# Will this change to a Trainium2 kernel pass its check?

The kernel runs 3 model parts in a row (ditxl, bertb, codegen350) on the 8 cores of one Trainium2 chip. It is written with Tile and Bass and kept as a source tree under src/, which a build step joins into one file. The check builds it, runs it in the instruction-level simulator with the race detector on, and compares the outputs with a reference. The source before the change passes.

## The change

~~~diff
--- a/src/bertb/config.py
+++ b/src/bertb/config.py
@@ -9,5 +9,5 @@
 B_V, B_O, G_A, B_A, B_DOWN, G_M, B_M, B_Q, B_K = 0, 6, 12, 18, 24, 30, 36, 42, 44
 C_GA, C_BA, C_UP, C_DOWN, ROWS = 46, 54, 62, 66, 74
 BROWS, WQKV, WO = 18, 20, 23
-WUP, WDN = (26, 28, 29, 30), (31, 32, 33, 35)
+WUP, WDN = (24, 25, 26, 27), (28, 30, 31, 32)
 
--- a/src/bertb/heads.py
+++ b/src/bertb/heads.py
@@ -2,10 +2,11 @@
 from src.bertb import config as c
 from src.bertb import qkv
 from src.ditxl.config import NT as N
-BASE = dict(pe=4 * N + 2, max=2 * N, row=2, exp=2 * N, pv=2, mix=4)
+BASE = dict(pe=4 * N + 4, max=2 * N, row=4, exp=2 * N, pv=2, mix=4)
+O_BANKS = (6, 7)
 def run(k):
     t, s, pe = k.t, k.s, k.pe
-    a = attn.Heads(c.NT, c.E, c.AUG, c.SCALE, qkv.BANKS, (6, 7), (t.b_qT0, t.b_qT1), (t.b_kT0, t.b_kT1), t.b_vA, t.b_pT, t.b_nmax, t.b_rec, t.b_mix, BASE)
+    a = attn.Heads(c.NT, c.E, c.AUG, c.SCALE, qkv.BANKS, O_BANKS, (t.b_qT0, t.b_qT1), (t.b_kT0, t.b_kT1), t.b_vA, t.b_pT, t.b_nmax, t.b_rec, t.b_mix, BASE)
     pe.wait_ge(s.bq_act, 2)
     pe.wait_ge(s.bq_dve, 2)
     for i in range(c.NT):
@@ -14,5 +15,6 @@
             pe.wait_ge(s.bq_act, 4)
         attn.s_tile(k, a, 0, i), attn.maximum(k, a, 0, i)
     pe.wait_ge(s.up_act, 10)
+    attn.row(k, a, 0, 0)
     attn.second_half(k, a)
 
--- a/src/codegen350/config.py
+++ b/src/codegen350/config.py
@@ -5,5 +5,5 @@
 EPS = 1e-5
 PIECE = 24
 GROUP = 8
-KEYS = (27, 34, 24, 25)
+KEYS = (34, 35, 29, 33)
 
--- a/src/common/attn.py
+++ b/src/common/attn.py
@@ -15,7 +15,7 @@
     elif h == 1 and i == 0:
         pe.wait_ge(s.at_max, b["max"] + n - 1)
     elif h == 1 and i == 1:
-        pe.wait_ge(s.at_row, b["row"] + 1)
+        pe.wait_ge(s.at_row, b["row"] + 1 + (n > 4))
     elif h == 1:
         pe.wait_ge(s.at_exp, b["exp"] + i - 1)
     r = i if h == 0 else n + 1 + 2 * i
@@ -26,28 +26,42 @@
 def maximum(k, a, h, i):
     s, dve, n = k.s, k.dve, a.n
     r = i if h == 0 else n + 1 + 2 * i
-    dve.wait_ge(s.at_pe, a.b["pe"] + r + 1)
+    dve.wait_ge(s.at_pe, a.b["pe"] + seen(a, r))
     dve.reduce_max(a.nmax[:, h * n + i : h * n + i + 1], slot(k, a, r)[:, : 128 * n], axis=AX.X, negate=True).then_inc(s.at_max, 1)
-def row(k, a, h):
+def parts(a):
+    return (0, 4, a.n) if a.n > 4 else (0, 0, a.n)
+def row(k, a, h, p):
     s, pe, n, b = k.s, k.pe, a.n, a.b
     r = n if h == 0 else 3 * n + 1
-    pe.wait_ge(s.at_max, b["max"] + n * (h + 1))
-    if h == 1:
+    first, last = parts(a)[p : p + 2]
+    if p == 0 and h == 0:
+        pe.wait_ge(s.at_max, b["max"] + n - 2)
+    elif p == 0:
         pe.wait_ge(s.at_exp, b["exp"] + n - 1)
+    if first == last:
+        return
+    pe.wait_ge(s.at_max, b["max"] + n * h + last)
     ps = slot(k, a, r)
-    for i in range(n):
-        last = pe.matmul(ps[a.aug : a.aug + 1, 128 * i : 128 * i + 128], a.nmax[:, h * n + i : h * n + i + 1], k.t.ident[:], start=True, stop=True)
-    last.then_inc(s.at_pe, 1)
-def empty_row(k, a, h, engine):
+    for i in range(first, last):
+        mm = pe.matmul(ps[a.aug : a.aug + 1, 128 * i : 128 * i + 128], a.nmax[:, h * n + i : h * n + i + 1], k.t.ident[:], start=True, stop=True)
+    mm.then_inc(s.at_pe, 1)
+def empty_row(k, a, h, p, engine):
     n = a.n
     r = n if h == 0 else 3 * n + 1
-    engine.wait_ge(k.s.at_pe, a.b["pe"] + r + 1)
-    out, ps = a.qT[h][a.aug : a.aug + 1, :], slot(k, a, r)[a.aug : a.aug + 1, : 128 * n]
-    (engine.copy(out, ps) if engine is k.act else engine.tensor_copy(out, ps)).then_inc(k.s.at_row, 1)
+    first, last = (128 * x for x in parts(a)[p : p + 2])
+    if first == last:
+        return
+    engine.wait_ge(k.s.at_pe, a.b["pe"] + seen(a, r) - 1 + (p == 1))
+    out, ps = a.qT[h][a.aug : a.aug + 1, first:last], slot(k, a, r)[a.aug : a.aug + 1, first:last]
+    done = engine.copy(out, ps) if engine is k.act else engine.tensor_copy(out, ps)
+    done.then_inc(k.s.at_row, 1)
+def seen(a, r):
+    more = a.n > 4
+    return r + 1 + more * ((r >= a.n) + (r >= 3 * a.n + 1))
 def t_tile(k, a, h, i):
     s, pe, n, b = k.s, k.pe, a.n, a.b
     if i == 0:
-        pe.wait_ge(s.at_row, b["row"] + h + 1)
+        pe.wait_ge(s.at_row, b["row"] + (h + 1) * (1 + (n > 4)))
     if h == 0:
         pe.wait_ge(s.at_max, b["max"] + n + i)
     elif i == 1:
@@ -62,7 +76,7 @@
 def exp(k, a, h, i):
     s, act, n = k.s, k.act, a.n
     r = n + 2 + 2 * i if h == 0 else 3 * n + 2 + i
-    act.wait_ge(s.at_pe, a.b["pe"] + r + 1)
+    act.wait_ge(s.at_pe, a.b["pe"] + seen(a, r))
     act.activation(a.pT[:, h, i, :], slot(k, a, r)[:, : 128 * n], ACT.Exp, scale=a.scale).then_inc(s.at_exp, 1)
 def pv(k, a, h, i):
     s, pe, n = k.s, k.pe, a.n
@@ -84,8 +98,8 @@
     dve.tensor_mul(a.mix[:, :, a.e * h : a.e * h + a.e], o[:, :, : a.e], a.rec[:].to_broadcast([128, n, a.e])).then_inc(s.at_mix, 1)
 def second_half(k, a):
     n = a.n
-    row(k, a, 0)
-    empty_row(k, a, 0, k.act)
+    row(k, a, 0, 1)
+    empty_row(k, a, 0, 1, k.act)
     for i in range(n):
         s_tile(k, a, 1, i)
         maximum(k, a, 1, i)
@@ -93,15 +107,18 @@
         exp(k, a, 0, i)
         if i:
             pv(k, a, 0, i - 1)
-    row(k, a, 1)
-    empty_row(k, a, 1, k.dve)
+    row(k, a, 1, 0)
+    empty_row(k, a, 1, 0, k.dve)
     pv(k, a, 0, n - 1)
-    finish(k, a, 0)
+    row(k, a, 1, 1)
+    empty_row(k, a, 1, 1, k.dve)
     for i in range(n):
         t_tile(k, a, 1, i)
         exp(k, a, 1, i)
         if i:
             pv(k, a, 1, i - 1)
+        else:
+            finish(k, a, 0)
     pv(k, a, 1, n - 1)
     finish(k, a, 1)
 
--- a/src/common/sems.py
+++ b/src/common/sems.py
@@ -1,6 +1,6 @@
 from src.common.stream import NAMES as STREAM
 DITXL = (
-    "w_q w_v b1_pe b1_dve rows_m rows_1 rows_d co_pe co_dve md_pe md_act md_dve md_h md_ha x_m1 x_m2 sd_pe sd_dve sd_act x_st ln_nm ln_ev ln_evd ln_tp qk_pe qk_act qk_dve qv_pe qv_act qt_pe qt_act qt_dve own_pe own_dve "
+    "w_q w_v b1_pe b1_dve rows_m rows_1 rows_d co_pe co_dve md_pe md_act md_dve md_h md_ha x_m1 x_m2 sd_st sd_ag sd_act ln_nm ln_ev ln_evd ln_tp qk_pe qk_act qk_dve qv_pe qv_act qt_pe qt_act qt_dve own_pe own_dve "
     "x_mix0 x_mix1 op_pe op_dve op_act x_h2_00 x_h2_01 x_h2_02 x_h2_10 x_h2_11 x_h2_12 up_pe up_act dn_pe dn_dve "
     "x_ff_00 x_ff_01 x_ff_02 x_ff_10 x_ff_11 x_ff_12 rd_pe rd_dve "
     "ro_pe ro_act x_y0_0 x_y0_1"
@@ -11,5 +11,5 @@
 CODEGEN350 = (
     "rows_c cr_pe cr_dve ck_pe ck_act ck_dve x_hand_c cl_pe cl_dve cl_act cq_pe cq_dve cq_act cs_pe cs_dve cs_act cf_pe cf_act cf_dve x_part x_out"
 ).split()
-NAMES = ["su_pool", "su_fix", "enda", "got0", "end", "got1", "late_q", "late_f", "late_v", "sent", "sent_ff", "sent0", "own0", "sent1", "own1", "at_pe", "at_max", "at_row", "at_exp", "at_pv", "at_mix", *DITXL, *BERTB, *CODEGEN350, *STREAM]
+NAMES = ["su_pool", "su_fix", "enda", "got0", "end", "got1", "end2", "late_q", "late_f", "late_v", "sent", "sent_ff", "sent0", "own0", "sent1", "own1", "at_pe", "at_max", "at_row", "at_exp", "at_pv", "at_mix", *DITXL, *BERTB, *CODEGEN350, *STREAM]
 
--- a/src/ditxl/config.py
+++ b/src/ditxl/config.py
@@ -11,5 +11,5 @@
 AUG = 96
 M1, M2 = 18, 36
 B_MOD, B_O, B_DOWN, B_V, B_UP, B_Q, B_K, ROWS = 0, 36, 45, 54, 63, 68, 70, 72
-XO, WM1, X, WK, WM2, WO, WUP, WDN, LOADS = 0, 2, 4, 10, 11, 13, 15, 16, 18
+WM1, X, WK, WO, WM2, XO, WUP, WDN, LOADS = 0, 2, 8, 9, 11, 13, 15, 16, 18
 
--- a/src/ditxl/heads.py
+++ b/src/ditxl/heads.py
@@ -1,4 +1,5 @@
 from src.common import attn
+from src.common.warm import warm
 from src.ditxl import config as c
 from src.ditxl import columns, mod, qkv
 def heads(k):
@@ -11,25 +12,31 @@
     bank = a.o_banks[1]
     qkv.tokens(k)
     columns.columns(k, 4)
-    columns.second_biases(k)
     qkv.turn(k, 0)
+    qkv.empty_turn(k, k.act, 0, 0), qkv.empty_turn(k, k.dve, 1, 0)
+    qkv.turn(k, 1)
+    qkv.empty_turn(k, k.act, 0, 1), qkv.empty_turn(k, k.act, 1, 1)
+    pe.wait_ge(s.qt_dve, 1)
+    tile(0)
     pe.wait_ge(s.co_dve, 1)
     qkv.v(k, 0)
-    pe.wait_ge(s.qt_act, 1)
-    pe.wait_ge(s.qt_dve, 1)
-    tile(0)
-    qkv.turn(k, 1)
-    qkv.v(k, 1)
     pe.wait_ge(s.qt_act, 2)
     tile(1)
-    pe.wait_ge(s.qt_dve, 2)
+    pe.wait_ge(s.qt_act, 3)
     tile(2)
+    qkv.v(k, 1)
+    tile(3)
     pe.wait_ge(s.qv_act, 2)
     mod.second_sums(k, bank)
-    tile(3)
     mod.second_rest(k, bank)
+    warm(k, a.o_banks[0], 1)
     tile(4)
+    columns.second_biases(k)
     mod.second_rows(k, bank)
     tile(5)
+    warm(k, a.o_banks[0], 2)
+    attn.row(k, a, 0, 0)
+    attn.empty_row(k, a, 0, 0, k.act)
+    warm(k, a.o_banks[0], 3)
     attn.second_half(k, a)
 
--- a/src/ditxl/ln1.py
+++ b/src/ditxl/ln1.py
@@ -1,15 +1,12 @@
 from src.common.kernel import ALU, BF
-from src.common.stream import RING
 from src.ditxl import config as c
+from src.ditxl.stats import moments, rstd
 def scale(k, j):
     t, s, dve = k.t, k.s, k.dve
-    i = c.X + j
-    dve.wait_ge(k.ring[i % RING], 16 * (i // RING + 1))
-    if j == 0:
-        dve.wait_ge(s.sd_act, 2)
+    dve.wait_ge(s.sd_act, 2 * j + 2)
     if j >= 3:
         dve.wait_ge(s.ln_tp, j - 2)
-    dve.tensor_scalar(t.d_xh[:, j % 3, :], t.d_x[:, j, :], t.d_mc[:, j, 0:1], t.d_rs[:, j : j + 1], ALU.subtract, ALU.mult).then_inc(s.ln_nm, 1)
+    dve.tensor_scalar(t.d_xh[:, j % 3, :], t.d_x[:, j, :], t.d_mv[:, j, 0:1], t.d_rs[:, j : j + 1], ALU.subtract, ALU.mult).then_inc(s.ln_nm, 1)
 def turn(k, j):
     t, s, pe = k.t, k.s, k.pe
     pe.wait_ge(s.ln_nm, j + 1)
@@ -29,4 +26,17 @@
     act.copy(out[:, 8, :], slot[:, 8, :]).then_inc(s.ln_ev, 1)
     dve.wait_ge(s.ln_tp, j + 1)
     dve.tensor_copy(out[:, 4:8, :], slot[:, 4:8, :]).then_inc(s.ln_evd, 1)
+def ln1(k, first, total):
+    moments(k, 0), rstd(k, 0)
+    first()
+    moments(k, 1), rstd(k, 1)
+    for j in range(c.NT):
+        scale(k, j), turn(k, j)
+        if j + 2 < c.NT:
+            moments(k, j + 2), rstd(k, j + 2)
+        if j:
+            empty(k, j - 1)
+        if j == c.NT - 2:
+            total()
+    empty(k, c.NT - 1)
 
--- a/src/ditxl/load.py
+++ b/src/ditxl/load.py
@@ -25,20 +25,19 @@
 ROW_DMAS = 8
 def first(k):
     t, g = k.t, lambda n: k.ins["ditxl_" + n]
-    x, xr = g("x").rearrange("(p j) d -> p j d", j=c.NT), g("x").rearrange("(h r l) d -> r h l d", h=2, r=8)
-    wm, one = g("w_mod"), 128 * c.M1
-    issue_by_rank(k, c.XO, 2, lambda r: [(t.d_xo[c.L * h : c.L * (h + 1), :], xr[r, h]) for h in range(2)])
+    x, wm, one = g("x").rearrange("(p j) d -> p j d", j=c.NT), g("w_mod"), 128 * c.M1
     issue(k, c.WM1, [(t.d_wm1[:], wm[0:128, :one]), (t.d_wm1b[:], wm[128:144, :one])])
     issue(k, c.X, [(t.d_x[:, j, :], x[:, j, :]) for j in range(c.NT)])
     issue(k, c.WK, [(t.d_wqkv[:, 1], g("w_k").rearrange("(k p) n -> p k n", p=128))])
 def second(k):
     t, g = k.t, lambda n: k.ins["ditxl_" + n]
     kp = lambda w: w.rearrange("(k p) n -> p k n", p=128)
-    wm, one = g("w_mod"), 128 * c.M1
+    wm, one, wo, wdn = g("w_mod"), 128 * c.M1, kp(g("w_o")), g("w_down")
+    xr = g("x").rearrange("(h r l) d -> r h l d", h=2, r=8)
+    issue(k, c.WO, [(t.d_wo[:, :5, :], wo[:, :5, :]), (t.d_wo[:, 5:, :], wo[:, 5:, :])])
     k.sp.wait_ge(k.s.md_h, 6)
     k.sp.wait_ge(k.s.md_ha, 3)
     issue(k, c.WM2, [(t.d_wm2[:], wm[0:128, one:]), (t.d_wm2b[:], wm[128:144, one:])])
-    wo, wdn = kp(g("w_o")), g("w_down")
-    issue(k, c.WO, [(t.d_wo[:, :5, :], wo[:, :5, :]), (t.d_wo[:, 5:, :], wo[:, 5:, :]), (t.d_wup[:], kp(g("w_up"))),
-                    (t.d_wdn[:, :4, :], kp(wdn[0:512, :])), (t.d_wdn[:64, 4, :], wdn[512:576, :])])
+    issue_by_rank(k, c.XO, 2, lambda r: [(t.d_xo[c.L * h : c.L * (h + 1), :], xr[r, h]) for h in range(2)])
+    issue(k, c.WUP, [(t.d_wup[:], kp(g("w_up"))), (t.d_wdn[:, :4, :], kp(wdn[0:512, :])), (t.d_wdn[:64, 4, :], wdn[512:576, :])])
 
--- a/src/ditxl/own.py
+++ b/src/ditxl/own.py
@@ -1,8 +1,11 @@
 from src.common.kernel import ALU, BF
+from src.common.stream import RING
 from src.ditxl import config as c
 def own_rows(k, bank):
     t, s, pe, dve = k.t, k.s, k.pe, k.dve
     pe.wait_ge(s.at_exp, 2 * c.NT)
+    for i in (c.XO, c.XO + 1):
+        pe.wait_ge(k.ring[i % RING], 16 * (i // RING + 1))
     ps = k.bank(bank, dt=BF)[:, : c.KC * 2 * c.L].rearrange("p (f h l) -> p f h l", h=2, l=c.L)
     for f in range(c.KC):
         last = pe.transpose(ps[:, f].rearrange("p h l -> p (h l)"), t.d_xo[:, 128 * f : 128 * f + 128], t.ident[: 2 * c.L, : 2 * c.L])
--- a/src/ditxl/plan.py
+++ b/src/ditxl/plan.py
@@ -13,8 +13,7 @@
         ("d_sh1", col, F32, "ln1", "qkv"), ("d_sc1", col, F32, "ln1", "qkv"),
         ("d_m2", [128, M2], F32, "qkv", "attn"), ("d_m2r", [M2, 128], F32, "qkv", "attn"),
         ("d_mod", [128, 4, KC], F32, "attn", "nout"), ("d_mbo", col, F32, "attn", "oproj"), ("d_mbd", col, F32, "attn", "nout"),
-        ("d_st", [2 * L, 3, 6], F32, "ln1", "ln1"), ("d_mv", [2 * L, 2], F32, "ln1", "ln1"), ("d_sr", [2, 2 * L], F32, "ln1", "ln1"),
-        ("d_sra", [2, 2, 8, L], F32, "load", "ln1"), ("d_mc", [128, NT, 2], F32, "ln1", "ln1"), ("d_rs", [128, NT], F32, "ln1", "ln1"),
+        ("d_st", [128, NT, 3, 6], F32, "ln1", "ln1"), ("d_mv", [128, NT, 2], F32, "ln1", "ln1"), ("d_rs", [128, NT], F32, "ln1", "ln1"),
         ("d_nmax", [128, 2 * NT], BF, "attn", "attn"), ("d_rec", [128, NT, 1], F32, "attn", "attn"),
     )
 def early(at):
--- a/src/ditxl/qkv.py
+++ b/src/ditxl/qkv.py
@@ -41,26 +41,27 @@
     act.wait_ge(s.qv_pe, u + 1)
     act.copy(t.d_vA[:, 3 * u : 3 * u + 3, :, : c.E], ps[:, :432].rearrange("p (i h e) -> p i h e", i=3, h=2)).then_inc(s.qv_act, 1)
 def turn(k, h):
-    t, s, pe, act, dve = k.t, k.s, k.pe, k.act, k.dve
+    t, s, pe = k.t, k.s, k.pe
     pe.wait_ge(s.qk_act, 3)
     pe.wait_ge(s.qk_dve, 3)
-    if h == 1:
-        pe.wait_ge(s.qt_act, 1)
     for i in range(2):
+        if (h, i) == (1, 1):
+            pe.wait_ge(s.qt_act, 1)
         ps = k.bank(TURN_BANK[h][i], 2)
         for n in range(c.NT):
             at = 144 * i + c.E * h
             last = pe.matmul(ps[: c.E, 128 * n : 128 * n + 128], t.d_qk[:, n, at : at + c.E], t.ident[:], start=True, stop=True)
         last.then_inc(s.qt_pe, 1)
-    q, kk = (t.d_qT0, t.d_qT1)[h], (t.d_kT0, t.d_kT1)[h]
-    col = lambda at: t.d_cols[: c.E, at + h : at + h + 1]
-    act.wait_ge(s.co_dve, 1)
-    act.wait_ge(s.su_fix, FIXED)
-    act.wait_ge(s.qt_pe, 2 * h + 1)
-    act.activation(q[: c.E, :], k.bank(TURN_BANK[h][0], 2)[: c.E, : c.T], ACT.Identity, bias=col(c.B_Q)).then_inc(s.qt_act, 1)
-    if h == 0:
-        dve.wait_ge(s.su_fix, FIXED)
-        dve.wait_ge(s.co_dve, 1)
-    dve.wait_ge(s.qt_pe, 2 * h + 2)
-    dve.tensor_scalar(kk[: c.E, :], k.bank(TURN_BANK[h][1], 2)[: c.E, : c.T], col(c.B_K), None, ALU.add).then_inc(s.qt_dve, 1)
+def empty_turn(k, engine, i, h):
+    t, s = k.t, k.s
+    out = ((t.d_qT0, t.d_qT1), (t.d_kT0, t.d_kT1))[i][h][: c.E, :]
+    at = (c.B_Q, c.B_K)[i] + h
+    ps, bias = k.bank(TURN_BANK[h][i], 2)[: c.E, : c.T], t.d_cols[: c.E, at : at + 1]
+    engine.wait_ge(s.co_dve, 1)
+    engine.wait_ge(s.su_fix, FIXED)
+    engine.wait_ge(s.qt_pe, 2 * h + i + 1)
+    if engine is k.act:
+        engine.activation(out, ps, ACT.Identity, bias=bias).then_inc(s.qt_act, 1)
+    else:
+        engine.tensor_scalar(out, ps, bias, None, ALU.add).then_inc(s.qt_dve, 1)
 
--- a/src/ditxl/stats.py
+++ b/src/ditxl/stats.py
@@ -1,39 +1,22 @@
-from src.common import exchange
 from src.common.kernel import ACT
 from src.common.setup import IDENT
 from src.common.stream import RING
 from src.ditxl import config as c
-def own(k, bank):
-    t, s, pe, dve = k.t, k.s, k.pe, k.dve
-    for i in (c.XO, c.XO + 1):
-        dve.wait_ge(k.ring[i % RING], 16 * (i // RING + 1))
+def moments(k, j):
+    t, s, dve = k.t, k.s, k.dve
+    i = c.X + j
+    dve.wait_ge(k.ring[i % RING], 16 * (i // RING + 1))
     for b in range(3):
-        last = dve.bn_stats(t.d_st[:, b, :], t.d_xo[:, 384 * b : 384 * b + 384])
-    last.then_inc(s.sd_dve, 1)
-    dve.wait_ge(s.sd_dve, 1)
-    dve.bn_aggr(t.d_mv[:], t.d_st[:]).then_inc(s.sd_dve, 1)
-    ps = k.bank(bank)[:2, : 2 * c.L]
-    pe.wait_ge(s.su_pool, IDENT + 1)
-    pe.wait_ge(s.sd_dve, 2)
-    pe.matmul(ps, t.d_mv[:], t.ident_f[: 2 * c.L, : 2 * c.L], start=True, stop=True).then_inc(s.sd_pe, 1)
-    dve.wait_ge(s.sd_pe, 1)
-    dve.tensor_copy(t.d_sr[:], ps).then_inc(s.sd_dve, 1)
-    k.pool.wait_ge(s.sd_dve, 3)
-    exchange.gather(k, t.d_sra[:], t.d_sr[:].rearrange("p (h l) -> p h l", h=2), s.x_st, "R p h l -> S p h R l")
-def columns(k, bank):
-    t, s, pe, dve, act = k.t, k.s, k.pe, k.dve, k.act
-    rows = t.d_sra[:].rearrange("p h r (a j) -> p (h r) a j", j=c.NT)
-    ps = k.bank(bank)[:, : 2 * c.NT]
-    pe.wait_ge(s.x_st, exchange.RECV)
-    pe.wait_ge(s.sd_dve, 3)
-    for j in range(c.NT):
-        last = pe.matmul(ps[:, 2 * j : 2 * j + 2], rows[:, :, :, j], t.ident_f[:2, :2], start=True, stop=True)
-    last.then_inc(s.sd_pe, 1)
-    dve.wait_ge(s.sd_pe, 2)
-    dve.tensor_copy(t.d_mc[:].rearrange("p j s -> p (j s)"), ps).then_inc(s.sd_dve, 1)
-    act.wait_ge(s.su_pool, IDENT + 3)
-    act.wait_ge(s.sd_dve, 4)
-    act.activation(t.d_rs[:], t.d_mc[:, :, 1], ACT.Ln, bias=t.eps6[:]).then_inc(s.sd_act, 1)
-    act.wait_ge(s.sd_act, 1)
-    act.activation(t.d_rs[:], t.d_rs[:], ACT.Exp, scale=-0.5).then_inc(s.sd_act, 1)
+        dve.bn_stats(t.d_st[:, j, b, :], t.d_x[:, j, 384 * b : 384 * b + 384]).then_inc(s.sd_st, 1)
+    dve.wait_ge(s.sd_st, 3 * j + 3)
+    dve.bn_aggr(t.d_mv[:, j, :], t.d_st[:, j, :, :]).then_inc(s.sd_ag, 1)
+def rstd(k, j):
+    t, s, act = k.t, k.s, k.act
+    out = t.d_rs[:, j : j + 1]
+    if j == 0:
+        act.wait_ge(s.su_pool, IDENT + 3)
+    act.wait_ge(s.sd_ag, j + 1)
+    act.activation(out, t.d_mv[:, j, 1:2], ACT.Ln, bias=t.eps6[:]).then_inc(s.sd_act, 1)
+    act.wait_ge(s.sd_act, 2 * j + 1)
+    act.activation(out, out, ACT.Exp, scale=-0.5).then_inc(s.sd_act, 1)
 
--- a/src/plan.py
+++ b/src/plan.py
@@ -42,6 +42,7 @@
 assert FREE >= 0, FREE
 BEFORE = {"c_row", "c_cs", "c_one", "c_csc", "c_swap", "c_rot"}
 BOTH = {"c_rot4", "c_hrow", "c_first", "c_fr", "c_bdn", "c_p", "c_k0", "c_k1", "c_k2", "c_k3", "c_ya", "c_nm"}
-LAST = {n for n, *_ in C_CONSTS + C_VALUES + C_WEIGHTS + C_WQKV + C_ACTS + K0 + K1 + K2 + K3 if n not in BEFORE} | {"ident", "ones", "eps5", "b_cols", "b_y", "b_out"}
+SUM = {"c_part", "c_pr", "c_blk", "c_y", "ident"}
+LAST = {n for n, *_ in C_CONSTS + C_VALUES + C_WEIGHTS + C_WQKV + C_ACTS + K0 + K1 + K2 + K3 if n not in BEFORE | SUM} | {"c_part"} | {"ident", "ones", "eps5", "b_cols", "b_y", "b_out"}
 FIRST = {n for n, *_ in PLAN if not n.startswith("c_")} - {"b_out"} | BEFORE | BOTH
 
--- a/src/schedule.py
+++ b/src/schedule.py
@@ -8,29 +8,20 @@
 from src.codegen350 import qkv as cqkv
 from src import stream_order as stream
 from src.codegen350.load import LATE
-from src.plan import FIRST, LAST
+from src.plan import FIRST, LAST, SUM
 from src.common import exchange, setup
 from src.common.warm import warm
-from src.ditxl import columns, down, heads, ln1, load, mod, oproj, out, own, qkv, stats, up
+from src.ditxl import columns, down, heads, ln1, load, mod, oproj, out, own, qkv, up
 BF, ACT = mybir.dt.bfloat16, mybir.ActivationFunctionType
 def start(k):
     k.act.preload_act_table_set("exp_and_others")
     setup.constants(k)
     load.early(k)
     qkv.fixed(k)
-    stats.own(k, 6)
     mod.silu(k, 7)
     k.act.preload_act_table_set("natural_log_exp_and_others")
-    columns.first_biases(k, 5)
-    mod.first(k, 7)
-    warm(k, 4, 8)
-    stats.columns(k, 6)
-    for j in range(7):
-        if j < 6:
-            ln1.scale(k, j), ln1.turn(k, j)
-        if j:
-            ln1.empty(k, j - 1)
-    mod.first_total(k, 7)
+    columns.first_biases(k, 6)
+    ln1.ln1(k, lambda: mod.first(k, 7), lambda: mod.first_total(k, 7))
     mod.apply_first(k)
 def ditxl(k):
     heads.run(k)
@@ -42,8 +33,6 @@
     warm(k, 7, 5)
     oproj.project(k, 0), oproj.ln2_start(k, 0), oproj.ln2_end(k, 0), oproj.send_h2(k, 0)
     oproj.project(k, 1)
-    keys.turns(k, 0, (1, 2, 3, 6))
-    keys.turned(k, k.pe, 4)
     up.up(k, 0, 0)
     oproj.ln2_start(k, 1)
     up.up(k, 0, 1)
@@ -65,6 +54,9 @@
     bheads.run(k)
     boproj.send_mix(k, 8)
     down.down(k, 1, 0, 5)
+    k.pe.wait_ge(k.s.at_mix, 8)
+    keys.turns(k, 0, (0, 4, 5))
+    keys.turned(k, k.pe, 3)
     boproj.project(k)
     down.down(k, 1, 5, 7)
     boproj.ln_start(k)
@@ -73,10 +65,10 @@
     k.act.preload_act_table(ACT.Gelu_apprx_tanh)
     ff.up(k), ff.residual(k)
     k.act.preload_act_table_set("natural_log_exp_and_others")
-    keys.turns(k, 4, (0, 6, 7))
+    keys.turns(k, 3, (0, 6, 7))
     ff.down(k)
     rot.ranks(k), rot.masks(k)
-    keys.turned(k, k.pe, 7)
+    keys.turned(k, k.pe, 6)
     ff.ln(k)
     cqkv.hand_over(k)
     k.pe.wait_ge(k.s.bd_act, 5)
@@ -89,7 +81,9 @@
     k.pe.wait_ge(k.s.bd_act, 5)
     k.pe.wait_ge(k.s.ro_act, 2)
     k.pe.wait_ge(k.s.cr_dve, rot.COLUMNS)
-    keys.turns(k, 7, (6, 7, 3, 4, 5))
+    keys.turns(k, 6, (6, 7, 3, 4, 5))
+    keys.turned(k, k.pe, 7)
+    keys.turns(k, 11, (6,))
 def codegen350(k):
     bout.rows(k)
     keys.turned(k, k.pe, 12)
@@ -101,7 +95,7 @@
     scores.exps(k)
     scores.values(k)
     cff.gelu(k)
-    cff.share(k), cff.finish(k)
+    cff.share(k)
 def program(k):
     tc, nc, s, t = k.tc, k.nc, k.s, k.t
     k.y0, k.y1 = nc.dram_tensor("y0_rows", [768, 1152], BF), nc.dram_tensor("y1_rows", [384, 768], BF)
@@ -126,10 +120,14 @@
     store((k.outs[0][:, :], k.y0[:, :]))
     with tc.tile_critical(name="codegen350", done={(s.end, 1): used(LAST) + [k.psum[:]], (s.got1, 1): [k.y1[:, :]]}):
         codegen350(k)
+        k.dve.memset(t.c_nm[:], 0.0).then_inc(s.end, 1)
         exchange.wait_rank0(k.sp, [s.x_y1_0], 1, s.sent1, s.own1)
         k.sp.nop().then_inc(s.got1, 1)
-        k.pool.wait_ge(s.x_out, exchange.RECV)
-        k.pool.wait_ge(s.sent, 17 * exchange.SENT)
-        k.pool.memset(t.c_nm[:], 0.0).then_inc(s.end, 1)
-    store((k.outs[1][:, :], k.y1[:, :]), (k.outs[2].rearrange("t (r f) -> t r f", r=8), t.c_y[:]))
+    store((k.outs[1][:, :], k.y1[:, :]))
+    with tc.tile_critical(name="sum", done={(s.end2, 1): used(SUM) + [k.psum[:]]}):
+        cff.finish(k)
+        k.sp.wait_ge(s.x_out, exchange.RECV)
+        k.sp.nop().then_inc(s.end2, 1)
+        k.pool.wait_ge(s.sent, 16 * exchange.SENT)
+    store((k.outs[2].rearrange("t (r f) -> t r f", r=8), t.c_y[:]))
 
--- a/src/stream_order.py
+++ b/src/stream_order.py
@@ -10,25 +10,27 @@
     b.rows(k)
     b.first(k)
     g.rows(k)
-    g.keys(k, 2), g.keys(k, 3)
+    b.up(k, 0), b.up(k, 1)
     wait(s.x_mix0, RECV)
     wait(s.at_pv, 2)
-    b.up(k, 0), g.keys(k, 0)
+    b.up(k, 2)
     wait(s.x_h2_02, RECV)
-    b.up(k, 1), b.up(k, 2)
+    b.up(k, 3), b.down(k, 0), g.keys(k, 2)
     wait(s.x_hand1, RECV)
     wait(s.op_pe, 10)
-    b.up(k, 3), b.down(k, 0), b.down(k, 1), b.down(k, 2)
+    b.down(k, 1), b.down(k, 2)
+    wait(s.x_bmix, RECV)
     wait(s.rd_pe, 3)
     b.down(k, 3)
-    wait(s.x_bmix, RECV)
+    g.keys(k, 3), g.keys(k, 0)
+    wait(s.bo_pe, 3)
+    g.qkv(k)
     wait(s.up_pe, 10)
     wait(s.dn_pe, 18)
     g.keys(k, 1)
-    wait(s.bo_pe, 3)
-    g.qkv(k)
     wait(s.bu_pe, 3)
     g.ff(k)
+    wait(s.x_hand_c, RECV)
     wait(s.bd_pe, 2)
     g.values(k, 0), g.values(k, 1)
     wait(s.rd_pe, 6)
~~~

## Review

The change touches the stats path, attention rows, stream slots, and the final critical section. How does src/schedule.py order the phases?

~~~text
$ cat -n src/schedule.py | sed -n '1,80p'
1	from concourse import mybir
2	from src.bertb import ff, qkv as bqkv
3	from src.bertb import heads as bheads
4	from src.bertb import oproj as boproj
5	from src.bertb import out as bout
6	from src.codegen350 import ff as cff
7	from src.codegen350 import keys, rot, scores
8	from src.codegen350 import qkv as cqkv
9	from src import stream_order as stream
10	from src.codegen350.load import LATE
11	from src.plan import FIRST, LAST
12	from src.common import exchange, setup
13	from src.common.warm import warm
14	from src.ditxl import columns, down, heads, ln1, load, mod, oproj, out, own, qkv, stats, up
15	BF, ACT = mybir.dt.bfloat16, mybir.ActivationFunctionType
16	def start(k):
17	    k.act.preload_act_table_set("exp_and_others")
18	    setup.constants(k)
19	    load.early(k)
20	    qkv.fixed(k)
21	    stats.own(k, 6)
22	    mod.silu(k, 7)
23	    k.act.preload_act_table_set("natural_log_exp_and_others")
24	    columns.first_biases(k, 5)
25	    mod.first(k, 7)
26	    warm(k, 4, 8)
27	    stats.columns(k, 6)
28	    for j in range(7):
29	        if j < 6:
30	            ln1.scale(k, j), ln1.turn(k, j)
31	        if j:
32	            ln1.empty(k, j - 1)
33	    mod.first_total(k, 7)
34	    mod.apply_first(k)
35	def ditxl(k):
36	    heads.run(k)
37	    mod.second_total(k, 0)
38	    oproj.send_mix(k)
39	    warm(k, 6, 6)
40	    own.own_rows(k, 2)
41	    bqkv.columns(k, 6)
42	    warm(k, 7, 5)
43	    oproj.project(k, 0), oproj.ln2_start(k, 0), oproj.ln2_end(k, 0), oproj.send_h2(k, 0)
44	    oproj.project(k, 1)
45	    keys.turns(k, 0, (1, 2, 3, 6))
46	    keys.turned(k, k.pe, 4)
47	    up.up(k, 0, 0)
48	    oproj.ln2_start(k, 1)
49	    up.up(k, 0, 1)
50	    oproj.ln2_end(k, 1), oproj.send_h2(k, 1)
51	    k.act.preload_act_table(ACT.Gelu_apprx_tanh)
52	    up.up(k, 0, 2)
53	    down.residual(k, 0)
54	    down.down(k, 0, 0, 9)
55	    down.total(k, 0, 0), bqkv.hand_over(k, 0)
56	    up.up(k, 1, 0)
57	    down.total(k, 0, 1), bqkv.hand_over(k, 1)
58	    down.total(k, 0, 2)
59	    up.up(k, 1, 1), up.up(k, 1, 2)
60	    k.act.preload_act_table_set("natural_log_exp_and_others")
61	def bertb(k):
62	    bqkv.fixed(k)
63	    boproj.residual(k)
64	    bqkv.products(k), bqkv.empty(k)
65	    bheads.run(k)
66	    boproj.send_mix(k, 8)
67	    down.down(k, 1, 0, 5)
68	    boproj.project(k)
69	    down.down(k, 1, 5, 7)
70	    boproj.ln_start(k)
71	    down.down(k, 1, 7, 9)
72	    boproj.ln_end(k)
73	    k.act.preload_act_table(ACT.Gelu_apprx_tanh)
74	    ff.up(k), ff.residual(k)
75	    k.act.preload_act_table_set("natural_log_exp_and_others")
76	    keys.turns(k, 4, (0, 6, 7))
77	    ff.down(k)
78	    rot.ranks(k), rot.masks(k)
79	    keys.turned(k, k.pe, 7)
80	    ff.ln(k)
~~~

The new piece order gives up 24 to 27, down 28 and 30 to 32, key pieces at 29, 33, 34 and 35. Hazards: slot numbers, key banks 0, 4, 5, SP waits that block, attention counts, d_st and d_xo memory, and the split critical block. How do cff.share and cff.finish use c_part, c_pr, c_blk, c_y and the engines?

~~~text
$ cat -n src/codegen350/ff.py | sed -n '1,80p'
1	from src.common import exchange
2	from src.common.kernel import ACT
3	from src.codegen350 import config as c
4	HID, SHARE, SUM = 3, (4, 5), 6
5	def up(k):
6	    t, s, pe, act = k.t, k.s, k.pe, k.act
7	    ps = k.bank(HID)[:, : 4 * c.B].rearrange("p (m b) -> p m b", m=4)
8	    for m in range(4):
9	        for j in range(c.KC):
10	            last = pe.matmul(ps[:, m, :], t.c_wup[:, j, 128 * m : 128 * m + 128], t.c_hT[:, j, :], start=j == 0, stop=j == c.KC - 1)
11	    last.then_inc(s.cf_pe, 1)
12	    act.wait_ge(s.cf_pe, 1)
13	def gelu(k):
14	    t, s = k.t, k.s
15	    ps = k.bank(HID)[:, : 4 * c.B].rearrange("p (m b) -> p m b", m=4)
16	    for m in range(4):
17	        k.act.activation(t.c_hid[:, m, :], ps[:, m, :], ACT.Gelu_apprx_tanh, bias=t.b_cols[:, 62 + m : 63 + m]).then_inc(s.cf_act, 1)
18	def share(k):
19	    t, s, pe, act, dve = k.t, k.s, k.pe, k.act, k.dve
20	    pe.wait_ge(s.cl_dve, 13)
21	    for a in range(2):
22	        o, at = k.bank(SHARE[a])[: c.B, :], slice(512 * a, 512 * a + 512)
23	        pe.matmul(o, t.c_fr[:], t.c_bdn[:, at], start=True, stop=False, skip_group_check=True)
24	        for i in range(4):
25	            pe.matmul(o[:, 128 * i : 128 * i + 128], t.c_xm[:, (4 * a + i) % c.XC, :], t.ident[:], start=False, stop=False, skip_group_check=True)
26	    for a in range(2):
27	        o, at = k.bank(SHARE[a])[: c.B, :], slice(512 * a, 512 * a + 512)
28	        for m in range(4):
29	            if a == 0:
30	                pe.wait_ge(s.cf_act, m + 1)
31	            pe.matmul(o, t.c_hid[:, m, :], t.c_wdn[:, m, at], start=False, stop=False, skip_group_check=True)
32	    pe.wait_ge(s.cs_dve, 10)
33	    for a in range(2):
34	        o, at = k.bank(SHARE[a])[: c.B, :], slice(512 * a, 512 * a + 512)
35	        for h in range(2):
36	            last = pe.matmul(o, t.c_mix[:, h, :], t.c_wo[:, h, at], start=False, stop=h == 1, skip_group_check=True)
37	        last.then_inc(s.cf_pe, 1)
38	    act.wait_ge(s.cf_pe, 2)
39	    act.copy(t.c_part[:, :512], k.bank(SHARE[0])[: c.B, :]).then_inc(s.cf_act, 1)
40	    dve.wait_ge(s.cf_pe, 3)
41	    dve.tensor_copy(t.c_part[:, 512:], k.bank(SHARE[1])[: c.B, :]).then_inc(s.cf_dve, 1)
42	def finish(k):
43	    t, s, pe, dve, pool = k.t, k.s, k.pe, k.dve, k.pool
44	    pool.wait_ge(s.cf_act, 5)
45	    pool.wait_ge(s.cf_dve, 1)
46	    exchange.scatter(k, t.c_pr[:], t.c_part[:], s.x_part, "R t (S f) -> S t R f")
47	    ps = k.bank(SUM)[: c.B, :128]
48	    pe.wait_ge(s.x_part, exchange.RECV)
49	    for r in range(8):
50	        last = pe.matmul(ps, t.ident[: c.B, : c.B], t.c_pr[:, r, :], start=r == 0, stop=r == 7)
51	    last.then_inc(s.cf_pe, 1)
52	    dve.wait_ge(s.cf_pe, 4)
53	    dve.tensor_copy(t.c_blk[:], ps).then_inc(s.cf_dve, 1)
54	    pool.wait_ge(s.cf_dve, 2)
55	    exchange.gather(k, t.c_y[:], t.c_blk[:], s.x_out, "R t f -> S t R f")
~~~

How does src/plan.py place the tensors in time and memory, and what do LAST and FIRST hold?

~~~text
$ cat -n src/plan.py | sed -n '1,60p'
1	from concourse import mybir
2	from src.common.arena import BASE, END, run
3	from src.bertb import plan as b
4	from src.codegen350 import plan as c
5	from src.ditxl import plan as d
6	BF, F32 = mybir.dt.bfloat16, mybir.dt.float32
7	f, z = "load", "cout"
8	CONST, at = run(
9	    0,
10	    ("ident", [128, 128], BF, f, z), ("ones", [128, 128], BF, f, z), ("ident_f", [128, 128], F32, f, z), ("eps6", [128, 1], F32, f, z), ("eps5", [128, 1], F32, f, z),
11	)
12	D_COLS, at = d.columns(at)
13	B_COLS, at = b.columns(at)
14	C_CONSTS, EARLY_AT = c.consts(at)
15	EARLY, MIDDLE_AT = d.early(EARLY_AT)
16	D_FF, b_ff_at = d.ff(EARLY_AT)
17	B_FF, k0_at = b.ff(b_ff_at)
18	K0, k0_end = c.key(k0_at, 0, "oproj")
19	B_ROUND0, _ = b.over_round0(EARLY_AT)
20	C_RECEIVED, _ = c.received(EARLY_AT + 2 * 6912)
21	V01, v01_end = c.values(EARLY_AT, (0, 1))
22	V23, values_end = c.values(EARLY_AT + 3 * 6912, (2, 3), c.LAST)
23	C_VALUES = C_RECEIVED + V01 + V23
24	C_WEIGHTS, weights_end = c.weights(b_ff_at)
25	MIDDLE, ROWS_AT = d.middle(MIDDLE_AT)
26	ff_at = MIDDLE_AT + 20736
27	B_OVER_WO, over_wo_end = b.over_wo(MIDDLE_AT)
28	B_OVER_FF, k1_at = b.over_ff(ff_at)
29	K1, k1_end = c.key(k1_at, 1, "boproj")
30	ROWS, FIRST_AT = d.rows(ROWS_AT)
31	B_ACTS, acts_end = b.acts(ROWS_AT)
32	B_FIRST, k2_at = b.first(FIRST_AT)
33	C_WQKV, _ = c.wqkv(FIRST_AT)
34	C_ACTS, c_acts_end = c.acts(FIRST_AT + 13824)
35	K2, k3_at = c.key(k2_at, 2, "load")
36	K3, end = c.key(k3_at, 3, "load")
37	PLAN = CONST + D_COLS + B_COLS + C_CONSTS + EARLY + D_FF + B_FF + C_VALUES + C_WEIGHTS + MIDDLE + B_ROUND0 + B_OVER_WO + B_OVER_FF
38	PLAN += C_WQKV + ROWS + B_ACTS + B_FIRST + C_ACTS + K0 + K1 + K2 + K3
39	FREE = END - BASE - end
40	assert v01_end <= EARLY_AT + 2 * 6912 and values_end <= b_ff_at and k0_end <= MIDDLE_AT and weights_end <= k0_at and over_wo_end <= ff_at and k1_end <= ROWS_AT
41	assert c_acts_end <= k2_at and acts_end <= FIRST_AT, (c_acts_end - k2_at, acts_end - FIRST_AT)
42	assert FREE >= 0, FREE
43	BEFORE = {"c_row", "c_cs", "c_one", "c_csc", "c_swap", "c_rot"}
44	BOTH = {"c_rot4", "c_hrow", "c_first", "c_fr", "c_bdn", "c_p", "c_k0", "c_k1", "c_k2", "c_k3", "c_ya", "c_nm"}
45	LAST = {n for n, *_ in C_CONSTS + C_VALUES + C_WEIGHTS + C_WQKV + C_ACTS + K0 + K1 + K2 + K3 if n not in BEFORE} | {"ident", "ones", "eps5", "b_cols", "b_y", "b_out"}
46	FIRST = {n for n, *_ in PLAN if not n.startswith("c_")} - {"b_out"} | BEFORE | BOTH
~~~

How does src/common/attn.py count at_pe, at_max and at_row, and which PSUM banks does slot give to each index?

~~~text
$ cat -n src/common/attn.py | sed -n '1,80p'
1	from src.common.kernel import ACT, ALU, AX
2	class Heads:
3	    def __init__(self, n, e, aug, scale, slots, o_banks, qT, kT, vA, pT, nmax, rec, mix, base):
4	        self.n, self.e, self.aug, self.scale, self.slots, self.o_banks = n, e, aug, scale, slots, o_banks
5	        self.qT, self.kT, self.vA, self.pT, self.nmax, self.rec, self.mix = qT, kT, vA, pT, nmax, rec, mix
6	        self.b = base
7	def slot(k, a, r):
8	    return k.bank(a.slots[r % 3], 2 if a.n > 4 else 1)
9	def spans(a):
10	    return [(x, min(512, 128 * a.n - x)) for x in range(0, 128 * a.n, 512)]
11	def s_tile(k, a, h, i):
12	    s, pe, n, b = k.s, k.pe, a.n, a.b
13	    if h == 0 and i >= 3:
14	        pe.wait_ge(s.at_max, b["max"] + i - 2)
15	    elif h == 1 and i == 0:
16	        pe.wait_ge(s.at_max, b["max"] + n - 1)
17	    elif h == 1 and i == 1:
18	        pe.wait_ge(s.at_row, b["row"] + 1)
19	    elif h == 1:
20	        pe.wait_ge(s.at_exp, b["exp"] + i - 1)
21	    r = i if h == 0 else n + 1 + 2 * i
22	    ps = slot(k, a, r)
23	    for x, w in spans(a):
24	        last = pe.matmul(ps[:, x : x + w], a.qT[h][:, 128 * i : 128 * i + 128], a.kT[h][:, x : x + w], start=True, stop=True)
25	    last.then_inc(s.at_pe, 1)
26	def maximum(k, a, h, i):
27	    s, dve, n = k.s, k.dve, a.n
28	    r = i if h == 0 else n + 1 + 2 * i
29	    dve.wait_ge(s.at_pe, a.b["pe"] + r + 1)
30	    dve.reduce_max(a.nmax[:, h * n + i : h * n + i + 1], slot(k, a, r)[:, : 128 * n], axis=AX.X, negate=True).then_inc(s.at_max, 1)
31	def row(k, a, h):
32	    s, pe, n, b = k.s, k.pe, a.n, a.b
33	    r = n if h == 0 else 3 * n + 1
34	    pe.wait_ge(s.at_max, b["max"] + n * (h + 1))
35	    if h == 1:
36	        pe.wait_ge(s.at_exp, b["exp"] + n - 1)
37	    ps = slot(k, a, r)
38	    for i in range(n):
39	        last = pe.matmul(ps[a.aug : a.aug + 1, 128 * i : 128 * i + 128], a.nmax[:, h * n + i : h * n + i + 1], k.t.ident[:], start=True, stop=True)
40	    last.then_inc(s.at_pe, 1)
41	def empty_row(k, a, h, engine):
42	    n = a.n
43	    r = n if h == 0 else 3 * n + 1
44	    engine.wait_ge(k.s.at_pe, a.b["pe"] + r + 1)
45	    out, ps = a.qT[h][a.aug : a.aug + 1, :], slot(k, a, r)[a.aug : a.aug + 1, : 128 * n]
46	    (engine.copy(out, ps) if engine is k.act else engine.tensor_copy(out, ps)).then_inc(k.s.at_row, 1)
47	def t_tile(k, a, h, i):
48	    s, pe, n, b = k.s, k.pe, a.n, a.b
49	    if i == 0:
50	        pe.wait_ge(s.at_row, b["row"] + h + 1)
51	    if h == 0:
52	        pe.wait_ge(s.at_max, b["max"] + n + i)
53	    elif i == 1:
54	        pe.wait_ge(s.at_exp, b["exp"] + n)
55	    elif i >= 3:
56	        pe.wait_ge(s.at_exp, b["exp"] + n + i - 2)
57	    r = n + 2 + 2 * i if h == 0 else 3 * n + 2 + i
58	    ps = slot(k, a, r)
59	    for x, w in spans(a):
60	        last = pe.matmul(ps[:, x : x + w], a.kT[h][:, 128 * i : 128 * i + 128], a.qT[h][:, x : x + w], start=True, stop=True)
61	    last.then_inc(s.at_pe, 1)
62	def exp(k, a, h, i):
63	    s, act, n = k.s, k.act, a.n
64	    r = n + 2 + 2 * i if h == 0 else 3 * n + 2 + i
65	    act.wait_ge(s.at_pe, a.b["pe"] + r + 1)
66	    act.activation(a.pT[:, h, i, :], slot(k, a, r)[:, : 128 * n], ACT.Exp, scale=a.scale).then_inc(s.at_exp, 1)
67	def pv(k, a, h, i):
68	    s, pe, n = k.s, k.pe, a.n
69	    pe.wait_ge(s.at_exp, a.b["exp"] + h * n + i + 1)
70	    w = a.e + 1
71	    o = k.bank(a.o_banks[h])
72	    for j in range(n):
73	        last = pe.matmul(o[:, w * j : w * j + w], a.pT[:, h, i, 128 * j : 128 * j + 128], a.vA[:, i, h, :w], start=i == 0 and j == 0, stop=i == n - 1, skip_group_check=True)
74	    if i == n - 1:
75	        last.then_inc(s.at_pv, 1)
76	def finish(k, a, h):
77	    s, dve, n, w = k.s, k.dve, a.n, a.e + 1
78	    o = k.bank(a.o_banks[h])[:, : n * w].rearrange("p (j w) -> p j w", w=w)
79	    dve.wait_ge(s.at_pv, a.b["pv"] + h + 1)
80	    if h == 1:
~~~

Attention works out: with n equal to 6 the counts are 6 score tiles, 2 row parts, 12 tiles, 2 row parts and 6 tiles, or 28, which is the new base 4*6+4, and both row parts go to a slot whose last reader has been counted. Which banks does src/ditxl/qkv.py use for tokens, turns and v, and which waits guard them before the change?

~~~text
$ cat -n src/ditxl/qkv.py | sed -n '1,70p'
1	from src.common.kernel import ACT, ALU
2	from src.common.stream import RING
3	from src.ditxl import config as c
4	TILE_BANK = (6, 7, 0, 1, 2, 3)
5	V_BANK = (4, 5)
6	TURN_BANK = ((6, 0), (2, 6))
7	def fixed(k):
8	    t, s, pool = k.t, k.s, k.pool
9	    todo = [(t.d_vA[:, :, :, c.E : c.E + 1], 1.0)] + [(v[64:128, :], 0.0) for v in (t.d_qT0, t.d_kT0, t.d_qT1, t.d_kT1)]
10	    todo += [(v[c.AUG : c.AUG + 1, :], 1.0) for v in (t.d_kT0, t.d_kT1)]
11	    pool.wait_ge(s.su_pool, 9)
12	    for i, (out, value) in enumerate(todo):
13	        pool.wait_ge(s.su_fix, i)
14	        pool.memset(out, value).then_inc(s.su_fix, 1)
15	FIXED = 7
16	def tokens(k):
17	    t, s, pe = k.t, k.s, k.pe
18	    pe.wait_ge(s.w_q, 16)
19	    pe.wait_ge(k.ring[c.WK % RING], 16 * (c.WK // RING + 1))
20	    for j in range(c.KC):
21	        pe.wait_ge((s.md_h, s.md_h, s.md_ha)[j % 3], (2 * (j // 3) + 1, 2 * (j // 3) + 2, j // 3 + 1)[j % 3])
22	        for n in range(c.NT):
23	            last = pe.matmul(k.bank(TILE_BANK[n])[:, :288], t.d_hT[:, j, 128 * n : 128 * n + 128], t.d_wqkv[:, 0:2, j, :], start=j == 0, stop=j == c.KC - 1)
24	            if j == c.KC - 1:
25	                last.then_inc(s.qk_pe, 1)
26	    for n in range(c.NT):
27	        engine, done = ((k.act, s.qk_act), (k.dve, s.qk_dve))[n % 2]
28	        engine.wait_ge(s.qk_pe, n + 1)
29	        src = k.bank(TILE_BANK[n])[:, :288]
30	        (engine.copy(t.d_qk[:, n, :], src) if engine is k.act else engine.tensor_copy(t.d_qk[:, n, :], src)).then_inc(done, 1)
31	def v(k, u):
32	    t, s, pe, act = k.t, k.s, k.pe, k.act
33	    if u == 0:
34	        pe.wait_ge(s.w_v, 16)
35	    ps = k.bank(V_BANK[u])
36	    for i in range(3):
37	        for j in range(c.KC):
38	            n = 128 * (3 * u + i)
39	            last = pe.matmul(ps[:, 144 * i : 144 * i + 144], t.d_hT[:, j, n : n + 128], t.d_wqkv[:, 2, j, :], start=j == 0, stop=j == c.KC - 1)
40	    last.then_inc(s.qv_pe, 1)
41	    act.wait_ge(s.qv_pe, u + 1)
42	    act.copy(t.d_vA[:, 3 * u : 3 * u + 3, :, : c.E], ps[:, :432].rearrange("p (i h e) -> p i h e", i=3, h=2)).then_inc(s.qv_act, 1)
43	def turn(k, h):
44	    t, s, pe, act, dve = k.t, k.s, k.pe, k.act, k.dve
45	    pe.wait_ge(s.qk_act, 3)
46	    pe.wait_ge(s.qk_dve, 3)
47	    if h == 1:
48	        pe.wait_ge(s.qt_act, 1)
49	    for i in range(2):
50	        ps = k.bank(TURN_BANK[h][i], 2)
51	        for n in range(c.NT):
52	            at = 144 * i + c.E * h
53	            last = pe.matmul(ps[: c.E, 128 * n : 128 * n + 128], t.d_qk[:, n, at : at + c.E], t.ident[:], start=True, stop=True)
54	        last.then_inc(s.qt_pe, 1)
55	    q, kk = (t.d_qT0, t.d_qT1)[h], (t.d_kT0, t.d_kT1)[h]
56	    col = lambda at: t.d_cols[: c.E, at + h : at + h + 1]
57	    act.wait_ge(s.co_dve, 1)
58	    act.wait_ge(s.su_fix, FIXED)
59	    act.wait_ge(s.qt_pe, 2 * h + 1)
60	    act.activation(q[: c.E, :], k.bank(TURN_BANK[h][0], 2)[: c.E, : c.T], ACT.Identity, bias=col(c.B_Q)).then_inc(s.qt_act, 1)
61	    if h == 0:
62	        dve.wait_ge(s.su_fix, FIXED)
63	        dve.wait_ge(s.co_dve, 1)
64	    dve.wait_ge(s.qt_pe, 2 * h + 2)
65	    dve.tensor_scalar(kk[: c.E, :], k.bank(TURN_BANK[h][1], 2)[: c.E, : c.T], col(c.B_K), None, ALU.add).then_inc(s.qt_dve, 1)
~~~

How does src/ditxl/heads.py order turns, v tiles and score tiles, and with which banks?

~~~text
$ cat -n src/ditxl/heads.py | sed -n '1,40p'
1	from src.common import attn
2	from src.ditxl import config as c
3	from src.ditxl import columns, mod, qkv
4	def heads(k):
5	    t = k.t
6	    zero = dict(pe=0, max=0, row=0, exp=0, pv=0, mix=0)
7	    return attn.Heads(c.NT, c.E, c.AUG, c.SCALE, (0, 2, 6), (4, 5), (t.d_qT0, t.d_qT1), (t.d_kT0, t.d_kT1), t.d_vA, t.d_pT, t.d_nmax, t.d_rec, t.d_mix, zero)
8	def run(k):
9	    a, s, pe = heads(k), k.s, k.pe
10	    tile = lambda i: (attn.s_tile(k, a, 0, i), attn.maximum(k, a, 0, i))
11	    bank = a.o_banks[1]
12	    qkv.tokens(k)
13	    columns.columns(k, 4)
14	    columns.second_biases(k)
15	    qkv.turn(k, 0)
16	    pe.wait_ge(s.co_dve, 1)
17	    qkv.v(k, 0)
18	    pe.wait_ge(s.qt_act, 1)
19	    pe.wait_ge(s.qt_dve, 1)
20	    tile(0)
21	    qkv.turn(k, 1)
22	    qkv.v(k, 1)
23	    pe.wait_ge(s.qt_act, 2)
24	    tile(1)
25	    pe.wait_ge(s.qt_dve, 2)
26	    tile(2)
27	    pe.wait_ge(s.qv_act, 2)
28	    mod.second_sums(k, bank)
29	    tile(3)
30	    mod.second_rest(k, bank)
31	    tile(4)
32	    mod.second_rows(k, bank)
33	    tile(5)
34	    attn.second_half(k, a)
~~~

The ditxl turn banks are pairs 6, 0, 2, 6, each emptied before its score tile by qt_act 1, qt_dve 1, qt_act 2 and qt_act 3. The new hazard that weighs most is up piece 0 and 1 issued before x_mix0 and at_pv, and up 3 and down 0 before x_hand1 and op_pe 10. Where does src/bertb/plan.py place those weights?

~~~text
$ cat -n src/bertb/plan.py | sed -n '1,80p'
1	from concourse import mybir
2	from src.common.arena import run
3	from src.bertb.config import D, E, FF, HC, KC, L, NT, ROWS, T
4	BF, F32 = mybir.dt.bfloat16, mybir.dt.float32
5	def columns(at):
6	    return run(at, ("b_rows", [ROWS, 128], BF, "load", "qkv"), ("b_cols", [128, ROWS], F32, "qkv", "cout"), ("b_up", [HC, 128], BF, "load", "bup"))
7	UP, DN = [128, KC, 768], [128, 6, D]
8	def first(at):
9	    return run(
10	        at,
11	        ("b_wqkv", [128, 3, KC, 128], BF, "load", "bqkv"), ("b_wo", [128, KC, D], BF, "load", "boproj"), ("b_pT", [128, 2, NT, T], BF, "battn", "battn"),
12	        ("b_wup0", UP, BF, "load", "bup"), ("b_wup1", UP, BF, "load", "bup"),
13	    )
14	def ff(at):
15	    return run(at, ("b_wup2", UP, BF, "oproj", "bup"), ("b_wup3", UP, BF, "oproj", "bup"), ("b_wdn0", DN, BF, "oproj", "bdn"))
16	def over_round0(at):
17	    return run(at, ("b_wdn3", DN, BF, "bqkv", "bdn"))
18	def over_wo(at):
19	    return run(at, ("b_wdn1", DN, BF, "upc", "bdn"), ("b_wdn2", DN, BF, "upc", "bdn"), ("b_out", [L, D], BF, "bout", "bout"))
20	def over_ff(at):
21	    return run(at, ("b_hid", [128, HC, L], BF, "bup", "bdn"), ("b_x1b", [128, KC, L], F32, "boproj", "bdn"))
22	def acts(at):
23	    ch = [128, KC, L]
24	    return run(
25	        at,
26	        ("b_xa", [128, 8, KC, L], BF, "upc", "bqkv"),
27	        *((f"b_{n}{h}", [128, T], BF, "upc", "battn") for n in ("qT", "kT") for h in range(2)),
28	        ("b_vT", [128, T], BF, "bqkv", "bqkv"), ("b_vA", [128, NT, 2, E + 1], BF, "upc", "battn"),
29	        ("b_nmax", [128, 2 * NT], BF, "battn", "battn"), ("b_rec", [128, NT, 1], F32, "battn", "battn"),
30	        ("b_mix", [128, NT, 128], BF, "battn", "battn"), ("b_mr", [L, 8, 128], BF, "upc", "boproj"), ("b_mT", ch, BF, "boproj", "boproj"),
31	        ("b_xb", ch, F32, "bqkv", "boproj"), ("b_r", ch, F32, "boproj", "bdn"), ("b_rb", ch, BF, "boproj", "bdn"), ("b_c", ch, BF, "boproj", "bdn"),
32	        ("b_sq", ch, BF, "boproj", "bdn"), ("b_rstd", [128, L], F32, "boproj", "bdn"), ("b_t", ch, BF, "boproj", "bdn"),
33	        ("b_x1", ch, BF, "boproj", "bdn"), ("b_y", ch, BF, "bdn", "bout"),
34	    )
~~~

Every weight destination keeps its guard: up 0 and 1 lie in the load region, up 2, up 3 and down 0 in the early region after at_pv 2, down 1 and 2 after op_pe 10. Removing keys.turned(4) before up may drop a covering wait on banks 1, 2, 3, 6 and 7. Which banks does src/ditxl/oproj.py use, and who empties them?

~~~text
$ cat -n src/ditxl/oproj.py | sed -n '1,80p'
1	from src.common import exchange
2	from src.common.kernel import ALU, BF
3	from src.common.norm_t import Norm, affine, center, copies, mean_pe, scaled, variance
4	from src.common.stream import RING
5	from src.ditxl import config as c
6	PE, DVE, ACT = 6, 15, 6
7	TURN = (0, 4)
8	GROUP = ((1, 2, 3), (5, 0, 4))
9	STATS = ((6, 7), (5, 0))
10	def send_mix(k):
11	    t, s = k.t, k.s
12	    k.pool.wait_ge(s.at_mix, 4)
13	    for u, h in enumerate(c.HALVES):
14	        exchange.scatter(k, t.d_mr[:, u], t.d_mix[64 * h : 64 * h + 64], (s.x_mix0, s.x_mix1)[u], "R (S a) j f -> S (a j) R f")
15	def project(k, u):
16	    t, s, pe, dve = k.t, k.s, k.pe, k.dve
17	    mr = t.d_mr[:, u].rearrange("p r f -> p (r f)")
18	    ps = k.bank(TURN[u], dt=BF)[:, : c.KC * c.L].rearrange("p (f l) -> p f l", l=c.L)
19	    pe.wait_ge((s.x_mix0, s.x_mix1)[u], exchange.RECV)
20	    if u == 0:
21	        pe.wait_ge(s.own_dve, 2)
22	    for f in range(c.KC):
23	        last = pe.transpose(ps[:, f, :], mr[:, 128 * f : 128 * f + 128], t.ident[: c.L, : c.L])
24	    last.then_inc(s.op_pe, 1)
25	    dve.wait_ge(s.op_pe, PE * u + 1)
26	    dve.tensor_tensor(t.d_mT[:, u], ps, t.d_cols[:, c.B_V : c.B_V + 9].unsqueeze(2).to_broadcast([128, c.KC, c.L]), ALU.add).then_inc(s.op_dve, 1)
27	    pe.wait_ge(s.op_dve, DVE * u + 1)
28	    if u == 0:
29	        for i in (c.WO, c.WO + 1):
30	            pe.wait_ge(k.ring[i % RING], 16 * (i // RING + 1))
31	    for g in range(3):
32	        out = k.bank(GROUP[u][g])
33	        for m in range(3):
34	            f = 3 * g + m
35	            for j in range(c.KC):
36	                last = pe.matmul(out[:, c.L * m : c.L * m + c.L], t.d_wo[:, j, 128 * f : 128 * f + 128], t.d_mT[:, u, j, :], start=j == 0, stop=j == c.KC - 1)
37	        last.then_inc(s.op_pe, 1)
38	        dve.wait_ge(s.op_pe, PE * u + 2 + g)
39	        for m in range(3):
40	            f = 3 * g + m
41	            last = dve.scalar_tensor_tensor(t.d_r[:, u, f, :], out[:, c.L * m : c.L * m + c.L], t.d_mod[:, 0, f : f + 1], t.d_xb[:, u, f, :], ALU.mult, ALU.add)
42	        last.then_inc(s.op_dve, 1)
43	def ln2(k, u):
44	    t, s = k.t, k.s
45	    base = {"pe": PE * u + 4, "dve": DVE * u + 1, "act": ACT * u}
46	    return Norm(t.d_r[:, u], t.d_rb[:, u], t.d_c[:, u], t.d_sq[:, u], t.d_rstd[:, u], t.d_t[:, u], t.eps6[:], c.D, STATS[u], (s.op_pe, s.op_dve, s.op_act), base)
47	def ln2_start(k, u):
48	    m = ln2(k, u)
49	    copies(k, m, 3), mean_pe(k, m, 3), center(k, m, 3)
50	def ln2_end(k, u):
51	    m, t = ln2(k, u), k.t
52	    variance(k, m, 3), scaled(k, m, 3), affine(k, m, 3, t.d_h2[:, u], t.d_mod[:, 2, :], t.d_mod[:, 1, :])
53	def send_h2(k, u):
54	    t, s = k.t, k.s
55	    for p in range(c.PIECES):
56	        k.pool.wait_ge(s.op_dve, DVE * u + 6 + 3 * p + 3)
57	        f = slice(3 * p, 3 * p + 3)
58	        exchange.gather(k, (t.d_h2a0, t.d_h2a1)[u][:, :, f, :], t.d_h2[:, u, f, :], getattr(s, f"x_h2_{u}{p}"), "R p k l -> S p R k l")
~~~

Which waits does src/ditxl/up.py make before it writes banks 1, 2, 3, 6 and 7?

~~~text
$ cat -n src/ditxl/up.py | sed -n '1,30p'
1	from src.common import exchange
2	from src.common.kernel import ACT
3	from src.common.stream import RING
4	from src.ditxl import config as c
5	BANKS = (1, 2, 3, 6, 7)
6	def up(k, u, p):
7	    t, s, pe, act = k.t, k.s, k.pe, k.act
8	    if p == 0 and u == 0:
9	        pe.wait_ge(k.ring[c.WUP % RING], 16 * (c.WUP // RING + 1))
10	    elif p == 0:
11	        pe.wait_ge(s.up_act, 5)
12	    pe.wait_ge(getattr(s, f"x_h2_{u}{p}"), exchange.RECV)
13	    for m, n in enumerate(c.CHUNKS):
14	        for j in range(3 * p, 3 * p + 3):
15	            last = pe.matmul(k.bank(BANKS[m])[:n, :384], t.d_wup[:, j, 128 * m : 128 * m + n], (t.d_h2a0, t.d_h2a1)[u][:, :, j, :], start=j == 0, stop=j == c.KC - 1)
16	        if p == c.PIECES - 1:
17	            last.then_inc(s.up_pe, 1)
18	    if p < c.PIECES - 1:
19	        return
20	    if u == 1:
21	        act.wait_ge(s.dn_pe, 9)
22	    for m, n in enumerate(c.CHUNKS):
23	        act.wait_ge(s.up_pe, 5 * u + m + 1)
24	        act.activation(t.d_hid[:n, m, :], k.bank(BANKS[m])[:n, :384], ACT.Gelu_apprx_tanh, bias=t.d_cols[:n, c.B_UP + m : c.B_UP + m + 1]).then_inc(s.up_act, 1)
~~~

Project 1 of oproj makes PE wait op_dve 16, past all 15 counts of half 0, so up needs no keys.turned. c_part is in both lists. How many sends use sent against 16*SENT, and who uses it?

~~~text
$ grep -rnE 'exchange\.(gather|scatter)|\bsent\b|_pe, 3\)|\.ln_nm' src
src/ditxl/down.py:32:            exchange.scatter(k, (t.d_pr0, t.d_pr1)[u][:, :, f, :], t.d_part[:, :, f, :], getattr(s, f"x_ff_{u}{p}"), "R p S m l -> S p R m l", s.sent_ff)
src/ditxl/stats.py:22:    exchange.gather(k, t.d_sra[:], t.d_sr[:].rearrange("p (h l) -> p h l", h=2), s.x_st, "R p h l -> S p h R l")
src/ditxl/mod.py:55:    exchange.gather(k, t.d_m1a[:], t.d_m1r[:], k.s.x_m1, "R b f -> S b R f")
src/ditxl/mod.py:85:    exchange.gather(k, t.d_m2a[:], t.d_m2r[:], k.s.x_m2, "R b f -> S b R f")
src/ditxl/ln1.py:12:    dve.tensor_scalar(t.d_xh[:, j % 3, :], t.d_x[:, j, :], t.d_mc[:, j, 0:1], t.d_rs[:, j : j + 1], ALU.subtract, ALU.mult).then_inc(s.ln_nm, 1)
src/ditxl/ln1.py:15:    pe.wait_ge(s.ln_nm, j + 1)
src/ditxl/oproj.py:14:        exchange.scatter(k, t.d_mr[:, u], t.d_mix[64 * h : 64 * h + 64], (s.x_mix0, s.x_mix1)[u], "R (S a) j f -> S (a j) R f")
src/ditxl/oproj.py:58:        exchange.gather(k, (t.d_h2a0, t.d_h2a1)[u][:, :, f, :], t.d_h2[:, u, f, :], getattr(s, f"x_h2_{u}{p}"), "R p k l -> S p R k l")
src/schedule.py:132:        k.pool.wait_ge(s.sent, 17 * exchange.SENT)
src/common/exchange.py:6:    k.pool.remote_dma_broadcast_einops(every, mine, sem, k.s.sent, repeat=pattern, sizes=sizes or None)
src/common/exchange.py:7:def scatter(k, every, mine, sem, pattern, sent=None):
src/common/exchange.py:8:    k.pool.remote_dma_broadcast_einops(every, mine, sem, sent or k.s.sent, rearrange=pattern)
src/common/exchange.py:9:def to_rank0(k, dst_of, src, sem, sent, own):
src/common/exchange.py:22:        k.pool.remote_dma(dst_of(rank), src, sem, sent, peer.pnc, peer.rid, engines)
src/common/exchange.py:23:def wait_rank0(engine, sems, sends, sent, own):
src/common/exchange.py:26:            engine.wait_ge(sent, sends * TO0)
src/common/sems.py:14:NAMES = ["su_pool", "su_fix", "enda", "got0", "end", "got1", "late_q", "late_f", "late_v", "sent", "sent_ff", "sent0", "own0", "sent1", "own1", "at_pe", "at_max", "at_row", "at_exp", "at_pv", "at_mix", *DITXL, *BERTB, *CODEGEN350, *STREAM]
src/stream_order.py:22:    wait(s.rd_pe, 3)
src/stream_order.py:28:    wait(s.bo_pe, 3)
src/stream_order.py:30:    wait(s.bu_pe, 3)
src/bertb/qkv.py:29:    exchange.gather(k, t.b_xa[:, :, f, :], t.d_y[:, 0, f, :], (s.x_hand0, s.x_hand1)[p], "R p k l -> S p R k l")
src/bertb/qkv.py:59:    act.wait_ge(s.bq_pe, 3)
src/bertb/oproj.py:14:    exchange.scatter(k, k.t.b_mr[:], k.t.b_mix[:], k.s.x_bmix, "R (S b) i f -> S (i b) R f")
src/codegen350/ff.py:40:    dve.wait_ge(s.cf_pe, 3)
src/codegen350/ff.py:46:    exchange.scatter(k, t.c_pr[:], t.c_part[:], s.x_part, "R t (S f) -> S t R f")
src/codegen350/ff.py:55:    exchange.gather(k, t.c_y[:], t.c_blk[:], s.x_out, "R t f -> S t R f")
src/codegen350/scores.py:39:    dve.wait_ge(s.cs_pe, 3)
src/codegen350/qkv.py:9:    exchange.gather(k, k.t.c_ya[:], k.t.b_y[:], k.s.x_hand_c, "R p k l -> S p R k l")
src/codegen350/qkv.py:33:    act.wait_ge(s.cq_pe, 3)
~~~

How does src/bertb/oproj.py count bo_pe, since g.qkv no longer has the up_pe 10 and dn_pe 18 waits ahead of it, and bo_pe 3 is the last wait before it overwrites the start of B_FIRST?

~~~text
$ cat -n src/bertb/oproj.py | sed -n '1,50p'
1	from src.common import exchange
2	from src.common.kernel import ALU, BF
3	from src.common.norm_t import Norm, affine, center, copies, mean_pe, scaled, variance
4	from src.common.stream import RING
5	from src.bertb import config as c
6	TURN, GROUP, STATS = 0, (4, 5), (6, 7)
7	def residual(k):
8	    t, s, dve = k.t, k.s, k.dve
9	    dve.wait_ge(s.rd_dve, 7)
10	    dve.wait_ge(s.bc_dve, 1)
11	    dve.tensor_tensor(t.b_xb[:], t.d_y[:, 0, : c.KC, :], t.b_cols[:, c.B_O : c.B_O + 6].unsqueeze(2).to_broadcast([128, c.KC, c.L]), ALU.add).then_inc(s.bo_dve, 1)
12	def send_mix(k, at_mix):
13	    k.pool.wait_ge(k.s.at_mix, at_mix)
14	    exchange.scatter(k, k.t.b_mr[:], k.t.b_mix[:], k.s.x_bmix, "R (S b) i f -> S (i b) R f")
15	def project(k):
16	    t, s, pe, dve = k.t, k.s, k.pe, k.dve
17	    ps = k.bank(TURN, dt=BF)[:, : c.KC * c.L].rearrange("p (f l) -> p f l", l=c.L)
18	    pe.wait_ge(s.x_bmix, exchange.RECV)
19	    for f in range(c.KC):
20	        last = pe.transpose(ps[:, f, :], t.b_mr[:, f, :], t.ident[: c.L, : c.L])
21	    last.then_inc(s.bo_pe, 1)
22	    dve.wait_ge(s.bo_pe, 1)
23	    dve.tensor_tensor(t.b_mT[:], ps, t.b_cols[:, c.B_V : c.B_V + 6].unsqueeze(2).to_broadcast([128, c.KC, c.L]), ALU.add).then_inc(s.bo_dve, 1)
24	    pe.wait_ge(k.ring[c.WO % RING], 16 * (c.WO // RING + 1))
25	    pe.wait_ge(s.bo_dve, 2)
26	    for g in range(2):
27	        out = k.bank(GROUP[g])[:, : 3 * c.L]
28	        for m in range(3):
29	            f = 3 * g + m
30	            for j in range(c.KC):
31	                last = pe.matmul(out[:, c.L * m : c.L * m + c.L], t.b_wo[:, j, 128 * f : 128 * f + 128], t.b_mT[:, j, :], start=j == 0, stop=j == c.KC - 1)
32	        last.then_inc(s.bo_pe, 1)
33	        dve.wait_ge(s.bo_pe, 2 + g)
34	        f = slice(3 * g, 3 * g + 3)
35	        dve.tensor_tensor(t.b_r[:, f, :], out.rearrange("p (f l) -> p f l", l=c.L), t.b_xb[:, f, :], ALU.add).then_inc(s.bo_dve, 1)
36	def ln(k):
37	    t, s = k.t, k.s
38	    return Norm(t.b_r[:], t.b_rb[:], t.b_c[:], t.b_sq[:], t.b_rstd[:], t.b_t[:], t.eps5[:], c.D, STATS, (s.bo_pe, s.bo_dve, s.bo_act), {"pe": 3, "dve": 2, "act": 0})
39	def ln_start(k):
40	    m = ln(k)
41	    copies(k, m, 2), mean_pe(k, m, 2), center(k, m, 2)
42	def ln_end(k):
43	    m, t = ln(k), k.t
44	    variance(k, m, 2), scaled(k, m, 2), affine(k, m, 2, t.b_x1[:], t.b_cols[:, c.G_A : c.G_A + 6], t.b_cols[:, c.B_A : c.B_A + 6])
~~~

The listing shows 17 sends on sent before the change: m1, m2, 2 mix, 6 h2, 2 hand, bmix, hand_c, part, out and the stats gather; 16 remain. bo_pe 3 follows the last read of b_wo, so g.qkv is guarded.

## Verdict

1. The change computes LayerNorm moments locally, splits the row step, moves turns and loads, and splits the last section.
2. attn.py: with n=6, at_pe reaches 6+2+12+2+6=28, the new 4*N+4; at_row reaches 4. Row part 0 follows score tile 5 on PE, and its slot waits at_max 4, so no live qT row or bank is overwritten.
3. qkv.py: turn pairs 6, 0, 2 and 6 are released by qt_act 1, qt_dve 1, qt_act 2 and qt_act 3.
4. Slots 24 to 35 are each used once, in issue order, and match KEYS, WUP and WDN.
5. Weights: b_wup0 and b_wup1 are placed from load; b_wup2, b_wup3 and b_wdn0 follow at_pv 2; b_wdn1 and b_wdn2 keep op_pe 10; c_wqkv follows bo_pe 3; c_k1 keeps up_pe 10 and dn_pe 18.
6. Key turns in banks 0, 4, 5 follow bertb attention, and turned(3) precedes boproj.project. Oproj's own op_dve wait of 16 covers up without the removed turned(4).
7. d_xo now has ring waits in own.py.
8. Sends on sent fall from 17 to 16.
9. The end value does not wait for ACT's c_part copy, the risk that weighs most; pool waits cf_act 5 before the scatter, and bank 6 differs from banks 4 and 5.
10. The stream waits show no cycle. Not read, among others: common/norm_t.py, warm.py, bertb/heads.py and codegen350/scores.py; these are likely sound.

Forecast: passes.

## The check

~~~text
tile_stack_ditxl_bertb_codegen350.py: 43 modules, 1776 lines
Relative error of output 0 in the simulator: 2.491e-03
Relative error of output 1 in the simulator: 5.698e-03
Relative error of output 2 in the simulator: 7.306e-03
1 passed
~~~

## What the pass rests on

The check passed with all three outputs close to the reference. This patch takes the qt_act wait off turn(1) and keeps it before tile(0). Does the race detector find the PSUM reuse of banks 6 and 7?

In src/ditxl/qkv.py the PE wait for qt_act 1 at h, i equal to (1, 1) holds the k1 turn off PSUM banks 6 and 7 until ACT has copied q0 out of them. The change issues both turns back to back, so this wait alone orders that reuse on the lines read. The patch moves the wait to just before tile(0) in src/ditxl/heads.py, so the read of d_qT0 stays ordered. PE can then overwrite q0 in PSUM while ACT reads it, which the race detector should report.

~~~diff
--- a/src/ditxl/heads.py
+++ b/src/ditxl/heads.py
@@ -16,6 +16,7 @@
     qkv.empty_turn(k, k.act, 0, 0), qkv.empty_turn(k, k.dve, 1, 0)
     qkv.turn(k, 1)
     qkv.empty_turn(k, k.act, 0, 1), qkv.empty_turn(k, k.act, 1, 1)
+    pe.wait_ge(s.qt_act, 1)
     pe.wait_ge(s.qt_dve, 1)
     tile(0)
     pe.wait_ge(s.co_dve, 1)
--- a/src/ditxl/qkv.py
+++ b/src/ditxl/qkv.py
@@ -45,8 +45,6 @@
     pe.wait_ge(s.qk_act, 3)
     pe.wait_ge(s.qk_dve, 3)
     for i in range(2):
-        if (h, i) == (1, 1):
-            pe.wait_ge(s.qt_act, 1)
         ps = k.bank(TURN_BANK[h][i], 2)
         for n in range(c.NT):
             at = 144 * i + c.E * h
~~~

The likely report is PsumBankConflict between a PE matmul of turn(1), i equal to 1, and the ACT activation that reads PSUM banks 6 and 7 into d_qT0.

~~~text
tile_stack_ditxl_bertb_codegen350.py: 43 modules, 1775 lines
E   concourse.bass_interp.WorkerRaceCondition: Worker process crashed during simulation: 1 (exit code 1), 2 (exit code 1), 3 (exit code 1), 4 (exit code 1), 5 (exit code 1), 6 (exit code 1), 7 (exit code 1), 8 (exit code 1)
E   Worker 1 raised bass_rust.PsumBankConflict: PSUM bank conflict (core 0): Activation READ(banks) and the earlier PE WRITE(banks) both use PSUM bank 6, partitions 0-31, and nothing orders them: the earlier instruction is PE instruction #175 and engine Activation is only synchronized with PE instructions through #162. Two engines may not access one 2048-byte PSUM bank within the same 32-partition quadrant at the same time, reads included and whether or not their bytes overlap (here partitions 0-71 on PE and 0-71 on Activation): the bank is one single-ported RAM per partition and the hardware does not arbitrate. On trn2 the NEFF runs to completion and NRT reports TRAINIUM_NC_ERROR_TYPE_PSUM_COLLISION (NRT_EXEC_COMPLETED_WITH_ERR, code 1004), a colliding read can return corrupted data and a colliding Activation or DVE write is mostly dropped; measured for every pairing of a PE write, an Activation read or write and a DVE read or write in one block, clean across quadrants and across banks. Order the two with a semaphore wait, or put them on different banks. (neuron-cc's scheduler fence
E   Prior Instruction I-1935 :  PE Matmult out=[dt.float32@banks_set+3072:[[4096, 72], [1, 128]]] in=[dt.bfloat16@timed_kernel/ident_94_set:[[128, 128], [1, 128]], dt.bfloat16@timed_kernel/d_qk_140_set+216:[[1728, 128], [1, 72]]] start_tensor_calc=True stop_tensor_calc=True tile_size=(128, 128) tile_position=(0, 0)  layer=timed_kernel
E   Current Instruction I-1922 : ACT Activation wait:S[qt_pe]>=1 out=[dt.bfloat16@timed_kernel/d_qT0_148_set:[[768, 72], [1, 768]]] in=[dt.float32@banks_set+3072:[[4096, 72], [1, 768]], dt.float32@timed_kernel/d_cols_100_set+68:[[72, 72], [1, 1]], 1, 0] func=ActivationFunctionType.Identity  update:S[qt_act]++1 layer=timed_kernel
E   Prior WRITE AP: PhysicalAccessPattern(ap=[[4096, 72], [1, 128]], offset=3072, dtype=dt.float32, dynamic_ap_info=None, memref='banks', memsetref='banks_set', shape_register=None, bass_ap=None)
E   Current READ AP: PhysicalAccessPattern(ap=[[4096, 72], [1, 768]], offset=3072, dtype=dt.float32, dynamic_ap_info=None, memref='banks', memsetref='banks_set', shape_register=None, bass_ap=None)
E   Prior Instruction Traceback:
E     File "test_sim_stack_ditxl_bertb_codegen350.py", line 1161, in test_tile_stack_ditxl_bertb_codegen350
E       _rtest()
E     File "test_sim_stack_ditxl_bertb_codegen350.py", line 867, in test_tile_stack_ditxl_bertb_codegen350
E       _ret = tile_stack_ditxl_bertb_codegen350_kernel(tc, ins, outs)
E     File "src/main.py:27, in tile_stack_ditxl_bertb_codegen350_kernel
E       schedule__program(k)
E     File "src/schedule.py:114, in schedule__program
E       schedule__ditxl(k)
E     File "src/schedule.py:27, in schedule__ditxl
E       ditxl_heads__run(k)
E     File "src/ditxl/heads.py:17, in ditxl_heads__run
E       ditxl_qkv__turn(k, 1)
E     File "src/ditxl/qkv.py:51, in ditxl_qkv__turn
E       last = pe.matmul(ps[: ditxl_config__E, 128 * n : 128 * n + 128], t.d_qk[:, n, at : at + ditxl_config__E], t.ident[:], start=True, stop=True)
E   Current Instruction Traceback:
E     File "test_sim_stack_ditxl_bertb_codegen350.py", line 1161, in test_tile_stack_ditxl_bertb_codegen350
E       _rtest()
E     File "test_sim_stack_ditxl_bertb_codegen350.py", line 867, in test_tile_stack_ditxl_bertb_codegen350
E       _ret = tile_stack_ditxl_bertb_codegen350_kernel(tc, ins, outs)
E     File "src/main.py:27, in tile_stack_ditxl_bertb_codegen350_kernel
E       schedule__program(k)
E     File "src/schedule.py:114, in schedule__program
E       schedule__ditxl(k)
E     File "src/schedule.py:27, in schedule__ditxl
E       ditxl_heads__run(k)
E     File "src/ditxl/heads.py:16, in ditxl_heads__run
E       ditxl_qkv__empty_turn(k, k.act, 0, 0), ditxl_qkv__empty_turn(k, k.dve, 1, 0)
E     File "src/ditxl/qkv.py:62, in ditxl_qkv__empty_turn
E       engine.activation(out, ps, common_kernel__ACT.Identity, bias=bias).then_inc(s.qt_act, 1)
E   (The other workers' errors are in this exception's `raised`, and on stderr.)
1 failed
~~~

## Why

The changed kernel passed. In src/ditxl/qkv.py, turn(0) puts q0 into PSUM banks 6 and 7, and turn(1) puts k1 into the same pair; PE waits for qt_act 1 in between, which ACT adds with its copy into d_qT0. With that wait moved to just before tile(0) in src/ditxl/heads.py, the run failed: worker 1 raised PsumBankConflict on bank 6, between a PE matmul of turn(1) and the ACT activation that waits for qt_pe 1 and adds to qt_act. The runs do not isolate the attention counts, the stream slots or the split last section.

In these runs, k1 in banks 6 and 7 held with PE's qt_act 1 wait ahead of its matmuls and failed with that wait behind them.

Read before the verdict: src/schedule.py:1-80, src/codegen350/ff.py:1-80, src/plan.py:1-60, src/common/attn.py:1-80, src/ditxl/qkv.py:1-70, src/ditxl/heads.py:1-40, src/bertb/plan.py:1-80, src/ditxl/oproj.py:1-80, src/ditxl/up.py:1-30, src/bertb/oproj.py:1-50.
